# Will this change to a Trainium2 kernel pass its check?

The kernel runs 3 model parts in a row (tinystar, lstm, stablelm) on the 8 cores of one Trainium2 chip. It is written with Tile and Bass and kept as a source tree under src/, which a build step joins into one file. The check builds it, runs it in the instruction-level simulator with the race detector on, and compares the outputs with a reference. The source before the change passes.

## The change

~~~diff
--- a/src/common/consts.py
+++ b/src/common/consts.py
@@ -10,8 +10,7 @@
         self.core = region.take("core_col", [P, 1], F32)
         self.minus_half = region.take("minus_half", [P, 1], F32)
         ident32 = self.ident32 = region.take("ident32", [P, P], F32)
-        scratch = arena.region("ring")
-        count = scratch.take("count8", [P, 8], F32)
+        count = region.take("count8", [P, 8], F32)
         self.pid = nc.partition_id()
         self.spark = region.take("spark", [P, 1], F32)
         self.loaded = lanes.dma()
--- a/src/duet.py
+++ b/src/duet.py
@@ -68,25 +68,23 @@
     def pieces(self):
         low, high = (0, 1), (2, 3)
         return (
-            (self.second_drive, self.by_step(2), self.by_step(3), self.own_inputs(0), self.drive(1, low), self.turn(2), self.late(3),
-             self.columns, self.warm(4)),
-            (self.turn(2), self.own_inputs(1), self.late(3), self.drive(1, high), self.warm(6)),
-            (self.product(0), self.first_rows, self.by_step(4), self.by_step(5), self.turn(1), self.late(3), self.turned_rows(0),
-             self.drive(2, low), self.turn(3), self.warm(2)),
-            (self.drive(2, high), self.warm(4), self.turn(1), self.statistics, self.own_inputs(2), self.late(3)),
-            (self.by_step(6), self.by_step(7), self.turn(2), self.late(3), self.qkv(0), self.drive(3, low), self.turn(2)),
-            (self.drive(3, high), self.turn(3), self.own_inputs(3), self.late(3), self.turn(1), self.qkv(1), self.rotate),
-            (self.product(1), self.queries, self.turn(2), self.late(3), self.scores(0), self.turned_rows(1), self.turn(2), self.decode.prepare,
-             self.scores(1), self.rows(0)),
-            (self.product(2), self.exp, self.turn(4), self.late(3), self.rows(1), self.scores(2), self.weigh(0), self.weigh(1),
-             self.turned_rows(2), self.scores(3), self.rows(2, 3), self.spread(0), self.spread(1)),
+            (self.second_drive, self.by_step(2), self.by_step(3), self.own_inputs(0), self.turn(2), self.late(3), self.drive(1, low), self.warm(2)),
+            (self.drive(1, high), self.by_step(4), self.by_step(5), self.own_inputs(1), self.turn(2), self.late(3), self.drive(2, low),
+             self.columns),
+            (self.product(0), self.first_rows, self.turn(3), self.late(3), self.turned_rows(0), self.drive(2, high), self.turn(1), self.warm(2)),
+            (self.statistics, self.by_step(6), self.by_step(7), self.late(3), self.own_inputs(2), self.drive(3, low)),
+            (self.qkv(0), self.turn(4), self.late(3), self.own_inputs(3), self.drive(3, high)),
+            (self.turn(4), self.late(3), self.qkv(1), self.rotate, self.qkv(2)),
+            (self.product(1), self.queries, self.decode.prepare, self.late(3), self.scores(0), self.turned_rows(1), self.scores(1), self.rows(0)),
+            (self.late(3), self.product(2), self.exp, self.rows(1), self.scores(2), self.weigh(0), self.weigh(1), self.turned_rows(2),
+             self.scores(3), self.rows(2, 3), self.spread(0), self.spread(1)),
         )
     def sends(self):
         ls, sl, gather = self.ls, self.sl, self.exchange.gather
         inputs = lambda n: lambda: start.send_inputs(ls, self.exchange, n)
         rows = lambda i: lambda: self.outputs.rows(self.exchange, ls, i)
         tokens = lambda: self.outputs.tokens(self.exchange, ls)
-        return ((inputs(4),), (inputs(5),), (lambda: gather(sl.x[:], ls.first[:]), inputs(6)), (inputs(7),), (rows(0),), (), (rows(1),),
+        return ((inputs(4), inputs(5)), (inputs(6),), (lambda: gather(sl.x[:], ls.first[:]), inputs(7)), (), (rows(0),), (), (rows(1),),
                 (rows(2), tokens))
     def run(self, outputs):
         self.outputs = outputs
@@ -106,7 +104,7 @@
                 norm.power(lanes, c, sl, self.exchange.cc.last_trigger)
                 with Section(lanes, "centre") as s:
                     self.turned(s)
-                    self.turn(3)(s)
+                    self.turn(4)(s)
         self.mix()
         for half in range(2):
             self.exchange.gather(sl.mixall[half][:].rearrange("p r u b -> p r (u b)"), sl.mixt[half][:].rearrange("p u b -> p (u b)"))
@@ -126,19 +124,18 @@
             self.stream.pump(s, len(self.stream.loads) - self.stream.sent)
             d.weigh(s, 2)
             d.weigh(s, 3)
-            self.qkv(2)(s)
+            d.mix(s, 0)
             d.new_weights(s, 0)
             d.spread(s, 2)
-            d.mix(s, 0)
-            d.spread(s, 3)
             d.mix(s, 1)
-            d.new_weights(s, 1)
             d.take(s, 0)
             d.take(s, 1)
+            d.spread(s, 3)
             self.product(3)(s)
             d.finish(s, 0)
             self.turned_rows(3)(s)
             d.mix(s, 2)
+            d.new_weights(s, 1)
             d.mix(s, 3)
             d.take(s, 2)
             d.take(s, 3)
--- a/src/schedule.py
+++ b/src/schedule.py
@@ -30,8 +30,8 @@
     w_back, w_in, h0a, h0b, c0, *rest = lstm_load.loads(ins, c, ls)
     start = [c0.over(slots[6]), h0a.over(slots[0]), h0b.over(slots[1]), *rest]
     heads = [*(half.over(slots[0]) for half in w_q), *(half.over(slots[1]) for half in w_k)]
-    return [*first, *second[:9], w_back, w_in, *second[9:], *keys[0], *keys[1], *start, *heads, *(half for pair in keys[2:] for half in pair), *w_v,
-            *values[:12], *w_o, *values[12:]]
+    return [*first, *second[:9], w_back, w_in, *keys[0], *keys[1], second[9], keys[2][0], second[10], keys[2][1], *start, *heads,
+            *(half for pair in keys[3:] for half in pair), *w_v, *values[:12], *w_o, *values[12:]]
 def run(tc, ins, outs):
     nc = tc.nc
     arena, lanes = Arena(nc), Lanes(tc, DMAS)
@@ -46,6 +46,6 @@
     buffers = [*(t[:] for t in (*ts.kvall, *ls.xt, *ls.state, sl.x, *sl.mixall, *sl.y2all)), *outputs.buffers()]
     with Exchange(tc, SENDS, buffers) as exchange:
         hand_over = lambda s, ready: lstm_start.turned(s, arena, c, ls, ready)
-        tinystar.run(lanes, arena, c, ts, stream, exchange, ins, vectors, ls.y0, hand_over)
+        tinystar.run(lanes, arena, c, ts, stream, exchange, ins, vectors, ls.y0, lambda s: keys.turn(s, 8), hand_over)
         Duet(lanes, arena, c, ls, sl, keys, stream, exchange, ins, vectors).run(outputs)
 
--- a/src/tinystar/ffn.py
+++ b/src/tinystar/ffn.py
@@ -44,7 +44,7 @@
                                                 bias=p.vec[l][:, B_UP + t:B_UP + t + 1]))
         groups.append(n)
     return groups
-def run(lanes, arena, c, p, l, stream, loads, y=None, tail=None):
+def run(lanes, arena, c, p, l, stream, loads, y=None, spare=None, tail=None):
     pairs = arena.pairs
     with Section(lanes, f"out{l}") as s:
         c.table(s, Act.Gelu_apprx_tanh)
@@ -65,6 +65,8 @@
         s.done(s.pe, p.ht, p.xn, pairs[0], pairs[2], pairs[3])
         s.done(s.act, p.ht, p.hid, p.vec[l], pairs[0], pairs[2], pairs[3])
         stream.pump(s, loads[1])
+        if spare:
+            spare(s)
         downs = [p.slots.take() for _ in range(4)]
         counts = residual(s, arena, c, p, l, p.hid, downs, D, lambda k: s.pe.wait(s.act, groups[k // 4]), y)
         if tail:
--- a/src/tinystar/layers.py
+++ b/src/tinystar/layers.py
@@ -1,18 +1,18 @@
 from src.tinystar import attend, ffn, project, start
 from src.tinystar.config import E, LAYERS
-def run(lanes, arena, c, p, stream, exchange, ins, vectors, y, tail):
+def run(lanes, arena, c, p, stream, exchange, ins, vectors, y, spare, tail):
     gap = start.run(lanes, arena, c, p, stream, ins, vectors)
     for l in range(LAYERS):
         project.run(lanes, arena, c, p, l, stream, (1, 2)[l])
         exchange.gather(p.kvall[l][:], p.kv[:])
         if l == 0:
             start.later(lanes, arena, c, p, ins, gap, vectors)
-        attend.run(lanes, arena, c, p, l, stream, (6, 5)[l])
+        attend.run(lanes, arena, c, p, l, stream, (6, 9)[l])
         if l == 0:
             start.second_vectors(lanes, arena, c, p)
             lanes.nc.gpsimd.memset(p.qt[E:E + 1, :, :], 0.0)
         if l == 0:
             ffn.run(lanes, arena, c, p, l, stream, (1, 5, 0))
         else:
-            ffn.run(lanes, arena, c, p, l, stream, (1, 13, 0), y, tail)
+            ffn.run(lanes, arena, c, p, l, stream, (1, 13, 0), y, spare, tail)
 
~~~

## Review

The change reorders pieces in duet.py and reorders loads in schedule.py. How are the pieces and the turns of src/duet.py laid out before the change?

~~~text
$ cat -n src/duet.py | sed -n '1,80p'
1	from src.common import norm
2	from src.common.order import Section
3	from src.common.types import Act
4	from src.common.warm import warm
5	from src.lstm import cell, project, start, steps
6	from src.lstm.config import EARLY
7	from src.stablelm import attend, heads, load, output
8	class Duet:
9	    def __init__(self, lanes, arena, c, ls, sl, keys, stream, exchange, ins, vectors):
10	        self.lanes, self.arena, self.c, self.ls, self.sl, self.stream, self.exchange = lanes, arena, c, ls, sl, stream, exchange
11	        self.keys, self.decode = keys, attend.Decode(lanes.nc, arena, c, sl)
12	        self.own, self.vectors, self.ins = lanes.dma(), vectors, ins
13	    def turn(self, n):
14	        return lambda s: self.keys.turn(s, n)
15	    def pump(self, n):
16	        return lambda s: self.stream.pump(s, n)
17	    def late(self, n):
18	        def piece(s):
19	            s.sp.wait(s.dve, s.dve.n)
20	            self.stream.pump(s, n)
21	        return piece
22	    def drive(self, i, quarters, step=(0, 1)):
23	        return lambda s: cell.drive(s, self.arena, self.c, self.ls, i, quarters, step)
24	    def second_drive(self, s):
25	        s.pe.wait(s.dve, s.dve.n)
26	        self.drive(0, range(4), (1,))(s)
27	    def columns(self, s):
28	        load.columns(s, self.arena, self.c, self.sl, 4)
29	    def warm(self, n):
30	        def piece(s):
31	            warm(s, self.arena, 5, self.c.ident[:], self.ls.w_back[:, 0, :], n)
32	            s.done(s.pe, self.c.ident)
33	        return piece
34	    def by_step(self, n):
35	        return lambda s: s.give(("inputs", n // 2), s.dve, cell.by_step(s, s.dve, self.ls, n // 2, n % 2))
36	    def own_inputs(self, i):
37	        def piece(s):
38	            s.sp.wait(s.dve, s.dve.n)
39	            project.own_columns(s, self.c, self.ls, i, self.own)
40	        return piece
41	    def product(self, i):
42	        return lambda s: project.product(s, self.arena, self.c, self.ls, i, 7)
43	    def turned_rows(self, i):
44	        return lambda s: project.turned(s, self.arena, self.c, self.ls, i, 7)
45	    def first_rows(self, s):
46	        project.first_rows(s, self.arena, self.c, self.ls, 6)
47	    def statistics(self, s):
48	        heads.statistics(s, self.sl)
49	        load.own_input(s, self.c, self.sl, self.own)
50	    def turned(self, s):
51	        heads.turned(s, self.arena, self.c, self.sl)
52	    def qkv(self, part):
53	        return lambda s: heads.project(s, self.arena, self.c, self.sl, part)
54	    def rotate(self, s):
55	        heads.rotate(s, self.sl)
56	    def queries(self, s):
57	        heads.spread(s, self.arena, self.c, self.sl, self.decode)
58	    def scores(self, g):
59	        return lambda s: self.decode.scores(s, g)
60	    def rows(self, *groups):
61	        return lambda s: self.decode.rows(s, *groups)
62	    def exp(self, s):
63	        self.c.table(s, Act.Exp)
64	    def weigh(self, g):
65	        return lambda s: self.decode.weigh(s, g)
66	    def spread(self, g):
67	        return lambda s: self.decode.spread(s, g)
68	    def pieces(self):
69	        low, high = (0, 1), (2, 3)
70	        return (
71	            (self.second_drive, self.by_step(2), self.by_step(3), self.own_inputs(0), self.drive(1, low), self.turn(2), self.late(3),
72	             self.columns, self.warm(4)),
73	            (self.turn(2), self.own_inputs(1), self.late(3), self.drive(1, high), self.warm(6)),
74	            (self.product(0), self.first_rows, self.by_step(4), self.by_step(5), self.turn(1), self.late(3), self.turned_rows(0),
75	             self.drive(2, low), self.turn(3), self.warm(2)),
76	            (self.drive(2, high), self.warm(4), self.turn(1), self.statistics, self.own_inputs(2), self.late(3)),
77	            (self.by_step(6), self.by_step(7), self.turn(2), self.late(3), self.qkv(0), self.drive(3, low), self.turn(2)),
78	            (self.drive(3, high), self.turn(3), self.own_inputs(3), self.late(3), self.turn(1), self.qkv(1), self.rotate),
79	            (self.product(1), self.queries, self.turn(2), self.late(3), self.scores(0), self.turned_rows(1), self.turn(2), self.decode.prepare,
80	             self.scores(1), self.rows(0)),
~~~

The lines showed the pieces with keys.turn, stream.pump(3) and one dve wait per late, and product, columns and warm on fixed bank numbers 7, 4 and 5. How do the sends and run drive these pieces in the rest of the file?

~~~text
$ cat -n src/duet.py | sed -n '80,145p'
80	             self.scores(1), self.rows(0)),
81	            (self.product(2), self.exp, self.turn(4), self.late(3), self.rows(1), self.scores(2), self.weigh(0), self.weigh(1),
82	             self.turned_rows(2), self.scores(3), self.rows(2, 3), self.spread(0), self.spread(1)),
83	        )
84	    def sends(self):
85	        ls, sl, gather = self.ls, self.sl, self.exchange.gather
86	        inputs = lambda n: lambda: start.send_inputs(ls, self.exchange, n)
87	        rows = lambda i: lambda: self.outputs.rows(self.exchange, ls, i)
88	        tokens = lambda: self.outputs.tokens(self.exchange, ls)
89	        return ((inputs(4),), (inputs(5),), (lambda: gather(sl.x[:], ls.first[:]), inputs(6)), (inputs(7),), (rows(0),), (), (rows(1),),
90	                (rows(2), tokens))
91	    def run(self, outputs):
92	        self.outputs = outputs
93	        lanes, arena, c, ls, sl = self.lanes, self.arena, self.c, self.ls, self.sl
94	        for n in range(EARLY):
95	            start.send_inputs(ls, self.exchange, n, hold=n == 1)
96	        with Section(lanes, "start_state") as s:
97	            start.start_state(s, arena, c, ls)
98	            c.table(s, Act.Sigmoid)
99	            load.small(s, self.ins, sl, self.vectors)
100	            s.sp.wait(s.act, s.act.n)
101	            self.stream.pump(s, 3)
102	            self.keys.turn(s, 4)
103	        for n, (pieces, sends) in enumerate(zip(self.pieces(), self.sends())):
104	            steps.run(lanes, arena, c, ls, n, self.exchange, pieces, sends)
105	            if n == 3:
106	                norm.power(lanes, c, sl, self.exchange.cc.last_trigger)
107	                with Section(lanes, "centre") as s:
108	                    self.turned(s)
109	                    self.turn(3)(s)
110	        self.mix()
111	        for half in range(2):
112	            self.exchange.gather(sl.mixall[half][:].rearrange("p r u b -> p r (u b)"), sl.mixt[half][:].rearrange("p u b -> p (u b)"))
113	        outputs.rows(self.exchange, ls, 3)
114	        outputs.store_tokens()
115	        for i in range(4):
116	            outputs.store_rows(i)
117	        for half in range(2):
118	            output.run(lanes, arena, sl, half)
119	            rows = slice(half * 64, half * 64 + 64)
120	            self.exchange.to_first(sl.y2all[half][rows], sl.y2[rows], lambda r: sl.y2all[half][rows, r, :])
121	        for half in range(2):
122	            outputs.store_last(sl.y2all[half], half)
123	    def mix(self):
124	        d = self.decode
125	        with Section(self.lanes, "mix") as s:
126	            self.stream.pump(s, len(self.stream.loads) - self.stream.sent)
127	            d.weigh(s, 2)
128	            d.weigh(s, 3)
129	            self.qkv(2)(s)
130	            d.new_weights(s, 0)
131	            d.spread(s, 2)
132	            d.mix(s, 0)
133	            d.spread(s, 3)
134	            d.mix(s, 1)
135	            d.new_weights(s, 1)
136	            d.take(s, 0)
137	            d.take(s, 1)
138	            self.product(3)(s)
139	            d.finish(s, 0)
140	            self.turned_rows(3)(s)
141	            d.mix(s, 2)
142	            d.mix(s, 3)
143	            d.take(s, 2)
144	            d.take(s, 3)
145	            d.finish(s, 1)
~~~

In what order does src/schedule.py list the loads, and over which slots do they lie?

~~~text
$ cat -n src/schedule.py | sed -n '1,50p'
1	from src.common.arena import Arena
2	from src.common.consts import Consts
3	from src.common.exchange import Exchange
4	from src.common.order import Lanes
5	from src.common.stream import RING, Stream
6	from src.duet import Duet
7	from src.outputs import Outputs
8	from src.lstm import load as lstm_load
9	from src.lstm import start as lstm_start
10	from src.lstm.config import STEPS
11	from src.lstm.plan import Plan as LstmPlan
12	from src.stablelm import load as stablelm_load
13	from src.stablelm.keys import Keys
14	from src.stablelm.plan import Plan as StablelmPlan
15	from src.tinystar import layers as tinystar
16	from src.tinystar import load as tinystar_load
17	from src.tinystar.plan import Plan as TinystarPlan
18	SENDS = 2 + STEPS + STEPS + 1 + 1 + STEPS // 2 + 2 + 2
19	DMAS = RING + 4
20	def all_loads(ins, lanes, c, ts, ls, sl):
21	    first, second = tinystar_load.loads(ins, ts, 0), tinystar_load.loads(ins, ts, 1)
22	    first[0].by(lanes.act)
23	    halves = stablelm_load.cache(sl.raw, ins["stablelm_k_past"], 2)
24	    keys = [halves[i:i + 2] for i in range(0, len(halves), 2)]
25	    values = stablelm_load.cache(sl.values, ins["stablelm_v_past"], 2)
26	    w_q, w_k, w_v, w_o = stablelm_load.weights(ins, sl)
27	    slots = ts.slots.tensors
28	    for i, load in enumerate(values[12:]):
29	        load.over(sl.keys[i // 2])
30	    w_back, w_in, h0a, h0b, c0, *rest = lstm_load.loads(ins, c, ls)
31	    start = [c0.over(slots[6]), h0a.over(slots[0]), h0b.over(slots[1]), *rest]
32	    heads = [*(half.over(slots[0]) for half in w_q), *(half.over(slots[1]) for half in w_k)]
33	    return [*first, *second[:9], w_back, w_in, *second[9:], *keys[0], *keys[1], *start, *heads, *(half for pair in keys[2:] for half in pair), *w_v,
34	            *values[:12], *w_o, *values[12:]]
35	def run(tc, ins, outs):
36	    nc = tc.nc
37	    arena, lanes = Arena(nc), Lanes(tc, DMAS)
38	    ts, ls, sl = TinystarPlan(arena), LstmPlan(arena), StablelmPlan(arena)
39	    stream = Stream(lanes)
40	    def first(s, c):
41	        tinystar_load.first(s, ins, c, ts, lanes.dma())
42	    c = Consts(lanes, arena, first)
43	    outputs = Outputs(nc, outs, c.pid)
44	    stream.add(all_loads(ins, lanes, c, ts, ls, sl))
45	    keys, vectors = Keys(sl), lanes.dma()
46	    buffers = [*(t[:] for t in (*ts.kvall, *ls.xt, *ls.state, sl.x, *sl.mixall, *sl.y2all)), *outputs.buffers()]
47	    with Exchange(tc, SENDS, buffers) as exchange:
48	        hand_over = lambda s, ready: lstm_start.turned(s, arena, c, ls, ready)
49	        tinystar.run(lanes, arena, c, ts, stream, exchange, ins, vectors, ls.y0, hand_over)
50	        Duet(lanes, arena, c, ls, sl, keys, stream, exchange, ins, vectors).run(outputs)
~~~

The lines of src/duet.py name keys.turn, and src/schedule.py builds Keys(sl) from src/stablelm/keys.py. On what does one turn wait, and which tile does it write?

~~~text
$ cat -n src/stablelm/keys.py | sed -n '1,17p'
1	from src.common.types import F32
2	from src.stablelm.config import CHUNK
3	BLOCK = 4
4	class Keys:
5	    def __init__(self, p):
6	        self.p, self.next = p, 0
7	    def turn(self, s, n):
8	        for q in range(self.next, self.next + n):
9	            i, at = q * BLOCK // CHUNK, q * BLOCK % CHUNK
10	            raw, keys = self.p.raw[i], self.p.keys[i]
11	            s.arrived(s.dve, raw)
12	            s.dve.wait_self()
13	            src = raw[:, at:at + BLOCK, :].rearrange("p b n -> p (b n)").bitcast(F32)
14	            out = keys[:, at:at + BLOCK].rearrange("p b n t -> p (b n t)").bitcast(F32)
15	            s.give(("turned", keys.name), s.dve, s.dve.mark(s.lanes.nc.vector.transpose(out, src)))
16	            s.done(s.dve, raw, keys)
17	        self.next += n
~~~

The lines of src/schedule.py name Stream and RING from src/common/stream.py. How does pump issue loads, which semaphores do they use, and what waits precede a load placed over an older tile?

~~~text
$ cat -n src/common/stream.py | sed -n '1,45p'
1	RING = 10
2	class Load:
3	    def __init__(self, tensor, *copies, run=None):
4	        self.tensor, self.copies, self.names, self.run, self.lane = tensor, copies, [tensor.name], run, None
5	    def by(self, lane):
6	        self.lane = lane
7	        return self
8	    def over(self, *tensors):
9	        self.names += [t.name for t in tensors]
10	        return self
11	class Slots:
12	    def __init__(self, tensors):
13	        self.tensors, self.put, self.got = tensors, 0, 0
14	    def free(self, s, *tensors):
15	        s.hand(s.pe, *tensors)
16	        for t in tensors:
17	            s.give(t.name, s.pe)
18	    def load(self, view):
19	        self.put += 1
20	        t = self.tensors[(self.put - 1) % len(self.tensors)]
21	        return Load(t, (t[:], view), run=1536)
22	    def halves(self, low, high):
23	        load = self.load(low)
24	        half = load.tensor.shape[0] // 2
25	        return Load(load.tensor, (load.tensor[0:half], low), (load.tensor[half:], high), run=1536)
26	    def take(self):
27	        self.got += 1
28	        return self.tensors[(self.got - 1) % len(self.tensors)]
29	class Stream:
30	    def __init__(self, lanes):
31	        self.lanes = lanes
32	        self.rings = [lanes.dma() for i in range(RING)]
33	        self.loads, self.sent = [], 0
34	    def add(self, loads):
35	        self.loads += loads
36	    def pump(self, s, n=1):
37	        for load in self.loads[self.sent:self.sent + n]:
38	            lane, queue = self.rings[self.sent % RING], load.lane or s.sp
39	            queue.wait(lane, lane.n)
40	            s.claim(queue, *load.names)
41	            for out, in_ in load.copies:
42	                s.load(lane, out, in_, run=load.run, engine=queue.engine)
43	            s.hand(lane, load.tensor)
44	            s.arrivals.setdefault(load.tensor.name, []).append((lane, lane.n))
45	            self.sent += 1
~~~

The halves of keys[2] now stand beside second[9] and second[10] in the order of src/schedule.py. How do cache and weights in src/stablelm/load.py build these loads?

~~~text
$ cat -n src/stablelm/load.py | sed -n '1,43p'
1	import concourse.bass as bass
2	from src.common.stream import Load
3	from src.common.types import P, Alu
4	from src.stablelm.config import CHUNK, E, GROUPS, KT, OWN, PER
5	def small(s, ins, p, lane):
6	    act = s.lanes.nc.scalar
7	    for n, name in enumerate(("stablelm_g_a", "stablelm_b_a")):
8	        s.load(lane, p.rows[n * KT:(n + 1) * KT, :], ins[name].rearrange("(r p) -> r p", p=P), engine=act)
9	    for n, name in enumerate(("stablelm_b_q", "stablelm_b_k", "stablelm_b_v")):
10	        s.load(lane, p.bias[:, n * OWN:(n + 1) * OWN], ins[name].rearrange("(o n) -> o n", o=1), engine=act)
11	    for n, name in enumerate(("stablelm_cos", "stablelm_cos", "stablelm_sin", "stablelm_sin")):
12	        s.load(lane, p.cs16[:, n, :], ins[name][0:1, :].partition_broadcast(P).rearrange("p o n -> p (o n)"), engine=act)
13	    s.done(lane, p.rows, p.bias, p.cs16)
14	def columns(s, arena, c, p, bank):
15	    nc, n = s.lanes.nc, 2 * KT
16	    ps = arena.bank16(bank)[:, 0:n]
17	    k = s.pe.mark(nc.tensor.transpose(ps, p.rows[:], c.ident[0:n, 0:n]))
18	    s.dve.mark(nc.vector.tensor_copy(p.cs[:], p.cs16[:]))
19	    for h in range(2):
20	        rows = slice(h * E, (h + 1) * E)
21	        s.dve.mark(nc.vector.tensor_copy(p.stack[rows, :], c.ident[rows, rows]))
22	    s.dve.mark(nc.vector.memset(p.quarter[:], 0.0))
23	    s.dve.wait_self()
24	    s.dve.mark(nc.vector.tensor_scalar(p.cs[:, 2, :], p.cs[:, 2, :], -1.0, None, Alu.mult))
25	    for g in range(GROUPS):
26	        rows = slice(g * PER, (g + 1) * PER)
27	        s.dve.mark(nc.vector.tensor_copy(p.place[rows, :], c.ident[rows, rows]))
28	        s.dve.mark(nc.vector.memset(p.quarter[rows, g:g + 1], 1.0))
29	    s.dve.wait(s.pe, k)
30	    s.dve.mark(nc.vector.tensor_copy(p.vec[:], ps))
31	    s.done(s.pe, p.rows, arena.pairs[bank // 2])
32	    s.done(s.dve, p.vec, p.cs, p.cs16, p.stack, p.place, p.quarter, c.ident, arena.pairs[bank // 2])
33	def cache(tensors, src, parts=1):
34	    n = CHUNK // parts
35	    view = lambda b: src[b:b + n].rearrange("b h (hi lo) e -> (h hi) b (lo e)", lo=4)
36	    return [Load(t, (t[:, k * n:(k + 1) * n, :], view(CHUNK * i + k * n)), run=512) for i, t in enumerate(tensors) for k in range(parts)]
37	def weights(ins, p):
38	    view = lambda name, ks: ins["stablelm_w_" + name].rearrange("(k p) n -> p k n", p=P)[:, ks]
39	    halves = (slice(0, KT // 2), slice(KT // 2, KT))
40	    return [[Load(t, (t[:, ks], view(name, ks))) for ks in halves] for t, name in zip((*p.w, p.w_o), "qkvo")]
41	def own_input(s, c, p, lane):
42	    src = p.x[:].rearrange("b (q r) n -> b q (r n)", r=2)[:, bass.ds(c.pid % 4, 1), :]
43	    s.load(lane, p.xown[:], src.rearrange("b q n -> b (q n)"), p.xown, p.x)
~~~

The change passes spare, a keys.turn of 8, into src/tinystar/ffn.py. What runs on each engine before and after that point, and how many loads are pumped there?

~~~text
$ cat -n src/tinystar/ffn.py | sed -n '1,79p'
1	from src.common import norm
2	from src.common.order import Section
3	from src.common.types import P, Act, Alu
4	from src.common.warm import warm
5	from src.tinystar.config import B_M, B_UP, D, EPS, G_M, KT, PARTS
6	from src.tinystar.project import normed
7	UP_BANKS = (4, 5, 0, 1, 4, 5)
8	def residual(s, arena, c, p, l, lhs, weights, row, ready, y=None):
9	    nc, n, counts = s.lanes.nc, 6 * len(weights), []
10	    for h, part in enumerate(PARTS):
11	        out = arena.bank(2 + h)[:, 0:part.stop - part.start]
12	        for k in range(n):
13	            ready(k)
14	            s.arrived(s.pe, weights[k // 6])
15	            nc.tensor.matmul(out, lhsT=lhs[:, k, :], rhs=weights[k // 6][:, k % 6, part], start=k == 0, stop=False)
16	        bias = p.rows[l][:, row + part.start:row + part.stop]
17	        m = s.pe.mark(nc.tensor.matmul(out, lhsT=c.ones[:, 0:P], rhs=bias, start=False, stop=True))
18	        s.dve.wait(s.pe, m)
19	        counts.append(s.dve.mark(nc.vector.tensor_tensor(p.x[h][:] if y is None else y[:, part], p.x[h][:], out, Alu.add)))
20	        if y is None:
21	            s.dve.wait_self()
22	            s.dve.mark(nc.vector.bn_stats(p.st[:, h, :], p.x[h][:]))
23	    return counts
24	def up(s, arena, p, l, weights, tiles):
25	    nc, groups = s.lanes.nc, []
26	    for g, bank in enumerate(UP_BANKS):
27	        s.claim(s.pe, bank)
28	        if g >= 4:
29	            s.pe.wait(s.act, groups[g - 4])
30	        for i in range(4):
31	            t = 4 * g + i
32	            w = weights[t // 6][:, :, t % 6::6]
33	            for k in range(KT):
34	                s.pe.wait(*tiles[k])
35	                last = nc.tensor.matmul(arena.bank(bank)[:, i * P:(i + 1) * P], lhsT=w[:, k, :], rhs=p.ht[:, k, :], start=k == 0, stop=k == KT - 1)
36	            if i == 3 or t % 6 == 5:
37	                n = s.pe.mark(last)
38	            if t % 6 == 5:
39	                p.slots.free(s, weights[t // 6])
40	        s.act.wait(s.pe, n)
41	        for i in range(4):
42	            t = 4 * g + i
43	            n = s.act.mark(nc.scalar.activation(p.hid[:, t, :], arena.bank(bank)[:, i * P:(i + 1) * P], Act.Gelu_apprx_tanh,
44	                                                bias=p.vec[l][:, B_UP + t:B_UP + t + 1]))
45	        groups.append(n)
46	    return groups
47	def run(lanes, arena, c, p, l, stream, loads, y=None, tail=None):
48	    pairs = arena.pairs
49	    with Section(lanes, f"out{l}") as s:
50	        c.table(s, Act.Gelu_apprx_tanh)
51	        w_o = p.slots.take()
52	        residual(s, arena, c, p, l, p.mix, [w_o], 0, lambda k: None)
53	        warm(s, arena, 0, c.ident[:], w_o[:, 0, 0:512], 7)
54	        p.slots.free(s, w_o)
55	        stream.pump(s, loads[0])
56	        norm.finish_stats(s, p, EPS)
57	        s.done(s.pe, p.mix, p.rows[l], c.ones, pairs[1], c.ident)
58	        s.done(s.dve, pairs[1], *p.x)
59	    norm.power(lanes, c, p)
60	    with Section(lanes, f"ffn{l}") as s:
61	        tiles = normed(s, arena, c, p, l, G_M, B_M)
62	        s.done(s.dve, p.mv, p.xn)
63	        ups = [p.slots.take() for _ in range(4)]
64	        groups = up(s, arena, p, l, ups, tiles)
65	        s.done(s.pe, p.ht, p.xn, pairs[0], pairs[2], pairs[3])
66	        s.done(s.act, p.ht, p.hid, p.vec[l], pairs[0], pairs[2], pairs[3])
67	        stream.pump(s, loads[1])
68	        downs = [p.slots.take() for _ in range(4)]
69	        counts = residual(s, arena, c, p, l, p.hid, downs, D, lambda k: s.pe.wait(s.act, groups[k // 4]), y)
70	        if tail:
71	            tail(s, counts)
72	            s.done(s.dve, p.rstd)
73	        else:
74	            warm(s, arena, 0, c.ident[:], downs[3][:, 0, 0:512], 7)
75	            norm.finish_stats(s, p, EPS)
76	        p.slots.free(s, *downs)
77	        stream.pump(s, loads[2])
78	        s.done(s.pe, p.hid, p.rows[l], pairs[1], c.ident, c.ones)
79	        s.done(s.dve, p.ht, p.vec[l], pairs[1], pairs[3], *p.x)
~~~

The order in src/schedule.py takes tinystar_load.loads for both layers. How many loads does each layer have, and which slots do they fill in turn?

~~~text
$ cat -n src/tinystar/load.py | sed -n '1,54p'
1	import concourse.bass as bass
2	from src.common.stream import Load
3	from src.common.types import P, Alu
4	from src.tinystar.config import B_A, B_KV, B_M, B_Q, B_UP, D, E, G_A, G_M, HEADS, KT, SCALE
5	def first(s, ins, c, p, lane):
6	    view = ins["tinystar_x"].rearrange("(i c) d -> i c d", c=8)[:, bass.ds(c.pid, 1), :]
7	    return s.load(lane, p.tokens[:], view.rearrange("i c d -> i (c d)"), p.tokens)
8	def key_value_weights(ins, p, l):
9	    view = lambda name: ins[name][l, :, :].rearrange("(p k) n -> p k n", k=KT)
10	    return Load(p.wkv[l], (p.wkv[l][:, :, 0:E], view("tinystar_w_k")), (p.wkv[l][:, :, E:P], view("tinystar_w_v")))
11	def first_vectors(s, ins, p, l, lane, engine=None):
12	    load = lambda out, in_: s.load(lane, out, in_, engine=engine)
13	    for at, name in ((G_A, "g_a"), (B_A, "b_a")):
14	        load(p.vec16[l][:, at:at + KT], ins["tinystar_" + name][l, :].rearrange("(p k) -> p k", k=KT))
15	    heads = ins["tinystar_b_q"][l, :].rearrange("(h e) -> h e", e=E)
16	    for h, name in enumerate(("b_k", "b_v")):
17	        cols = slice(h * E, (h + 1) * E)
18	        load(p.vrows[l][0:HEADS, cols], heads)
19	        load(p.vrows[l][HEADS:HEADS + 1, cols], ins["tinystar_" + name][l:l + 1, :])
20	    s.done(lane, p.vrows[l], p.vec16[l])
21	def other_vectors(s, ins, p, l, lane):
22	    load = lambda out, in_: s.load(lane, out, in_)
23	    for at, name in ((G_M, "g_m"), (B_M, "b_m")):
24	        load(p.other16[l][:, at - G_M:at - G_M + KT], ins["tinystar_" + name][l, :].rearrange("(p k) -> p k", k=KT))
25	    up = ins["tinystar_b_up"][l, :].rearrange("(b p k) -> p b k", p=P, k=KT)
26	    load(p.other16[l][:, B_UP - G_M:].rearrange("p (b k) -> p b k", k=KT), up)
27	    for h, name in enumerate(("b_o", "b_down")):
28	        load(p.rows[l][0:1, h * D:(h + 1) * D], ins["tinystar_" + name][l:l + 1, :])
29	    s.done(lane, p.rows[l], p.other16[l])
30	def first_columns(s, arena, c, p, l, bank, lane):
31	    nc = s.lanes.nc
32	    n = HEADS + 1
33	    ps = arena.bank16(bank)[:, 0:n]
34	    s.pe.wait(lane, lane.n)
35	    k = s.pe.mark(nc.tensor.transpose(ps, p.vrows[l][:], c.ident[0:n, 0:n]))
36	    s.done(s.pe, p.vrows[l])
37	    s.dve.wait(lane, lane.n)
38	    s.dve.mark(nc.vector.tensor_copy(p.vec[l][:, 0:G_M], p.vec16[l][:]))
39	    s.dve.wait(s.pe, k)
40	    s.dve.mark(nc.vector.tensor_scalar(p.vec[l][:, B_Q:B_KV], ps[:, 0:HEADS], SCALE, None, Alu.mult))
41	    s.dve.mark(nc.vector.tensor_copy(p.vec[l][:, B_KV:B_KV + 1], ps[:, HEADS:n]))
42	    s.done(s.dve, p.vec[l], p.vec16[l])
43	def other_columns(s, p, l):
44	    s.dve.mark(s.lanes.nc.vector.tensor_copy(p.vec[l][:, G_M:B_Q], p.other16[l][:]))
45	    s.done(s.dve, p.vec[l], p.other16[l])
46	def blocks(ins, p, l):
47	    view = lambda name: ins[name][l, :, :].rearrange("(p k) n -> p k n", k=KT)
48	    up = view("tinystar_w_up")
49	    down = ins["tinystar_w_down"][l, :, :].rearrange("(b p k) n -> b p k n", p=P, k=KT)
50	    w_o = ins["tinystar_w_o"][l, :, :].rearrange("(u k e) n -> u e k n", u=2, e=E)
51	    loads = [p.slots.load(view("tinystar_w_q")), p.slots.halves(w_o[0], w_o[1])]
52	    return loads + [p.slots.load(up[:, :, b * D:(b + 1) * D]) for b in range(4)] + [p.slots.load(down[b]) for b in range(4)]
53	def loads(ins, p, l):
54	    return [key_value_weights(ins, p, l), *blocks(ins, p, l)]
~~~

The qkv parts, statistics, turned and rotate are in src/stablelm/heads.py. Which banks and tiles do they use, and how do they wait for one another?

~~~text
$ cat -n src/stablelm/heads.py | sed -n '1,80p'
1	from src.common import moves, norm
2	from src.common.types import P, Alu, Axis
3	from src.stablelm.config import BATCH, E, EPS, GROUPS, HEADS, KT, OWN, PER, ROT
4	def halves(p):
5	    x = p.x[:].rearrange("b r n -> b (r n)")
6	    return [x[:, h * 512:(h + 1) * 512] for h in range(2)]
7	def statistics(s, p):
8	    norm.stats(s, halves(p), p, EPS)
9	    s.done(s.dve, p.x)
10	def turned(s, arena, c, p):
11	    ready = [norm.centre(s, p.xn[:, h * 512:(h + 1) * 512], x, p) for h, x in enumerate(halves(p))]
12	    s.done(s.dve, p.mv, p.rstd, p.xn, p.x)
13	    for h, lane in enumerate((s.dve, s.act)):
14	        ps = arena.bank16(6 + h)
15	        n = norm.turn(s, c, 6 + h, ps, [p.xn[:, k * P:(k + 1) * P] for k in range(4 * h, 4 * h + 4)], ready[h])
16	        lane.wait(s.pe, n)
17	        for k in (*range(4 * h, 4 * h + 4), *range(8 + 4 * h, 12 + 4 * h)):
18	            i = k % 4
19	            norm.scale(s, lane, p.ht[:, k, :], ps[:, i * P:(i + 1) * P], p.vec[:, k:k + 1], p.vec[:, KT + k:KT + k + 1])
20	        s.give(6 + h, lane)
21	        s.done(lane, p.ht, p.vec, arena.pairs[3])
22	    s.done(s.pe, p.xn, c.ident, arena.pairs[3])
23	def project(s, arena, c, p, n):
24	    nc = s.lanes.nc
25	    bank, cols = 6 + n % 2, slice(n * OWN, (n + 1) * OWN)
26	    s.claim(s.pe, bank)
27	    ps = arena.bank(bank)[:, 0:OWN]
28	    for k in range(KT):
29	        nc.tensor.matmul(ps, lhsT=p.ht[:, k, :], rhs=p.w[n][:, k, :], start=k == 0, stop=False)
30	    k = s.pe.mark(nc.tensor.matmul(ps, lhsT=c.ones[:, 0:P], rhs=p.bias[:, cols], start=False, stop=True))
31	    s.give(p.w[n].name, s.pe, k)
32	    lane = s.dve if n % 2 else s.act
33	    s.give(bank, lane, moves.copy_after(s, lane, p.qkv[:, cols], ps, (s.pe, k)))
34	    s.hand(s.pe, p.ht)
35	    s.done(s.pe, p.w[n], p.bias, c.ones, arena.pairs[3])
36	    s.done(lane, p.qkv, arena.pairs[3])
37	def rotate(s, p):
38	    nc = s.lanes.nc
39	    x = p.qkv[:, 0:2 * OWN].rearrange("p (h t r) -> p h t r", h=2 * HEADS, r=ROT)[:, :, 0:2, :]
40	    a, b = (p.rot[:, i, :].rearrange("p (h t r) -> p h t r", t=2, r=ROT) for i in range(2))
41	    s.dve.wait_self()
42	    s.dve.mark(nc.vector.tensor_tensor(a, x, p.cs[:, 0:2, :].unsqueeze(1).to_broadcast([P, 2 * HEADS, 2, ROT]), Alu.mult))
43	    for t in range(2):
44	        one = p.cs[:, 2 + t:3 + t, :].to_broadcast([P, 2 * HEADS, ROT])
45	        s.dve.mark(nc.vector.tensor_tensor(b[:, :, t, :], x[:, :, 1 - t, :], one, Alu.mult))
46	    s.dve.wait_self()
47	    n = s.dve.mark(nc.vector.tensor_tensor(x, a, b, Alu.add))
48	    s.dve.wait_self()
49	    q, k = p.qkv[:, 0:OWN], p.qkv[:, OWN:2 * OWN]
50	    s.dve.mark(nc.vector.tensor_tensor(k, q, k, Alu.mult))
51	    s.dve.wait_self()
52	    s.dve.mark(nc.vector.tensor_reduce(p.stat[:, 7, :], k.rearrange("p (h e) -> p h e", e=E), axis=Axis.X, op=Alu.add))
53	    moves.copy_after(s, s.act, p.qd[:], q, (s.dve, n))
54	    s.done(s.dve, p.qkv, p.rot, p.cs, p.stat)
55	    s.done(s.act, p.qkv, p.qd)
56	def regroup(s, p, ps, values, out, picks, rows=slice(0, P)):
57	    nc, n = s.lanes.nc, rows.stop - rows.start
58	    spread = p.conv[:, picks, 0:n].rearrange("p (c j) -> p c j", j=PER)
59	    cols = n // PER
60	    first = rows.start // PER
61	    wide = values[:, first:first + cols].unsqueeze(2).to_broadcast([P, cols, PER])
62	    k = s.dve.mark(nc.vector.tensor_tensor(spread, wide, p.place[:].unsqueeze(1).to_broadcast([P, cols, PER]), Alu.mult))
63	    s.pe.wait(s.dve, k)
64	    k = s.pe.mark(nc.tensor.matmul(ps[rows, 0:GROUPS], lhsT=p.conv[:, picks, 0:n], rhs=p.quarter[:], start=True, stop=True))
65	    k = moves.copy_after(s, s.dve, out[rows], ps[rows, 0:GROUPS], (s.pe, k))
66	    s.done(s.pe, p.conv, p.quarter)
67	    s.done(s.dve, p.conv, p.place, p.stat)
68	    return k
69	def spread(s, arena, c, p, decode):
70	    cleared = s.dve.mark(s.lanes.nc.vector.memset(p.qx[:], 0.0))
71	    ps = arena.bank16(6)[:, 0:2 * P]
72	    s.claim(s.pe, 6)
73	    n = moves.turn(s, c, ps, [p.qd[:, t::2] for t in range(2)])
74	    for h, lane in enumerate((s.dve, s.act, s.dve, s.act)):
75	        rows = slice(h * PER, (h + 1) * PER)
76	        src = ps[rows].rearrange("p (t b) -> p t b", b=BATCH)
77	        s.give(6, lane, moves.copy_after(s, lane, p.qx[rows, :, h, :], src, (s.pe, n), (s.dve, cleared)))
78	        decode.note(s, lane, "queries")
79	        s.done(lane, p.qx, arena.pairs[3])
80	    s.claim(s.pe, 7)
~~~

Hazards: src/stablelm/heads.py project has no arrived for w_v, now read in step 5; key halves may move past turns; two hands of sl_ht now fall in one section. How many loads does src/tinystar/start.py pump?

~~~text
$ cat -n src/tinystar/start.py | sed -n '1,60p'
1	from src.common import moves, norm
2	from src.common.order import Section
3	from src.common.types import F32, P, Alu
4	from src.tinystar import load
5	from src.tinystar.config import E, EPS, NEG, PARTS, ROWS
6	def gaps(nc, gap):
7	    for g in range(P // ROWS):
8	        nc.gpsimd.iota(gap[ROWS * g:ROWS * (g + 1), :], [[-128, 2], [-1, 8], [-8, 16]], base=0, channel_multiplier=8,
9	                       allow_small_or_imprecise_dtypes=True)
10	def rows_beyond(s, p):
11	    nc = s.lanes.nc
12	    s.dve.mark(nc.vector.memset(p.qt[E:P, :, :], 0.0))
13	    s.dve.mark(nc.vector.memset(p.kt[E:P, :, :], 1.0))
14	    s.dve.mark(nc.vector.memset(p.vt[:, :, E:], 1.0))
15	    s.done(s.dve, p.qt, p.kt, p.vt)
16	def masks(s, arena, c, p, gap):
17	    nc = s.lanes.nc
18	    s.dve.mark(nc.vector.tensor_scalar(gap[:], gap[:], c.core[:, 0:1], 0.0, Alu.add, Alu.is_ge))
19	    s.dve.wait_self()
20	    n = s.dve.mark(nc.vector.tensor_scalar(p.mask[:], gap[:], 1.0, -NEG, Alu.subtract, Alu.mult))
21	    s.pe.wait(s.dve, n)
22	    ps = arena.bank16(6)[:, 0:2 * P]
23	    n = moves.turn(s, c, ps, [p.mask[:, j * P:(j + 1) * P] for j in range(2)])
24	    moves.copy_after(s, s.act, p.maskt[:].rearrange("p j n -> p (j n)"), ps, (s.pe, n))
25	    s.done(s.dve, gap, p.mask, c.core)
26	    s.done(s.act, p.maskt, arena.pairs[3])
27	    s.done(s.pe, arena.pairs[3])
28	def run(lanes, arena, c, p, stream, ins, vectors):
29	    nc = lanes.nc
30	    gap = arena.region("act", skip=36 * 1024).take("gap", [P, 2 * P], F32)
31	    gaps(nc, gap)
32	    with Section(lanes, "start") as s:
33	        load.first_vectors(s, ins, p, 0, vectors, nc.scalar)
34	        stream.pump(s, 2)
35	        rows_beyond(s, p)
36	        norm.stats(s, [p.tokens[:, part] for part in PARTS], p, EPS)
37	        for part, x in zip(PARTS, p.x):
38	            moves.copy(s, s.act, x[:], p.tokens[:, part])
39	        s.done(s.act, p.tokens, *p.x)
40	        s.done(s.dve, p.tokens)
41	        load.first_columns(s, arena, c, p, 0, 4, vectors)
42	        s.done(s.pe, arena.pairs[2], c.ident)
43	        s.done(s.dve, arena.pairs[2])
44	    return gap
45	def later(lanes, arena, c, p, ins, gap, vectors):
46	    with Section(lanes, "masks") as s:
47	        masks(s, arena, c, p, gap)
48	        load.other_vectors(s, ins, p, 0, vectors)
49	        load.first_vectors(s, ins, p, 1, vectors)
50	        load.other_vectors(s, ins, p, 1, vectors)
51	        s.done(s.pe, p.mask, c.ident)
52	def second_vectors(lanes, arena, c, p):
53	    with Section(lanes, "vectors") as s:
54	        load.other_columns(s, p, 0)
55	        load.other_columns(s, p, 1)
56	        load.first_columns(s, arena, c, p, 1, 5, Arrived())
57	        s.done(s.pe, arena.pairs[2], c.ident)
58	        s.done(s.dve, arena.pairs[2])
59	class Arrived:
60	    n = 0
~~~

The count of loads still open is that of start in src/schedule.py, which takes the rest from src/lstm/load.py. How many loads does that file return?

~~~text
$ cat -n src/lstm/load.py | sed -n '1,18p'
1	import concourse.bass as bass
2	from src.common.stream import Load
3	from src.common.types import P
4	from src.lstm.config import HID
5	def gate_columns(pid, w, src):
6	    view = src.rearrange("(k p) (g c u) -> p g c k u", p=P, g=4, c=8)
7	    return Load(w, *((w[:, :, q * P:(q + 1) * P], view[:, q, bass.ds(pid, 1), :, :].rearrange("p c k u -> p (c k) u")) for q in range(4)))
8	def own(pid, view):
9	    return view[:, bass.ds(pid, 1)]
10	def loads(ins, c, p):
11	    bias = ins["lstm_b_in"].rearrange("(o g c u) -> o g c u", o=1, g=4, c=8)
12	    b_in = Load(p.b_in, *((p.b_in[:, q * P:(q + 1) * P], bias[:, q, bass.ds(c.pid, 1), :].rearrange("o c u -> o (c u)")) for q in range(4)))
13	    c0 = own(c.pid, ins["lstm_c0"].rearrange("b (c u) -> b c u", c=8)).rearrange("b c u -> b (c u)")
14	    b_row = own(c.pid, ins["lstm_b_o"].rearrange("(o c n) -> o c n", o=1, c=8)).rearrange("o c n -> o (c n)")
15	    w_own = own(c.pid, ins["lstm_w_o"].rearrange("(k p) (c u) -> p c k u", p=P, c=8)).rearrange("p c k u -> p (c k) u")
16	    h0 = [Load(t, (t[:], ins["lstm_h0"][:, i * HID // 2:(i + 1) * HID // 2])) for i, t in enumerate(p.h0)]
17	    return [gate_columns(c.pid, p.w_back, ins["lstm_w_back"]), gate_columns(c.pid, p.w_in, ins["lstm_w_in"]), *h0, Load(p.c0, (p.c0[:], c0)),
18	            Load(p.b_row, (p.b_row[:], b_row)), b_in, Load(p.w_own, (p.w_own[:], w_own))]
~~~

src/tinystar/start.py pumps 2 and src/lstm/load.py lists 8, so w_v has places 50 and 51, sent in step 2. The pieces drive and by_step call src/lstm/cell.py, and the change moves drive(2), drive(3) and by_step(4) to earlier steps. Which banks do drive and the cell use, and which inputs and waits do they need?

~~~text
$ cat -n src/lstm/cell.py | sed -n '1,63p'
1	from src.common import moves
2	from src.common.types import P, Act, Alu
3	from src.lstm.config import CELL, FORGET, FT, IN, KT, OUT, SEQS
4	def gate(arena, i, t, q, n=1):
5	    bank = t if q < OUT else 1 - t
6	    return arena.bank(2 * (i % 2) + bank)[:, q * SEQS:(q + n) * SEQS]
7	def fold(s, p):
8	    both = p.w_in[:, 0:2, :]
9	    s.dve.mark(s.lanes.nc.vector.tensor_tensor(both, both, p.w_in[:, FT:KT, :], Alu.add))
10	    s.hand(s.dve, p.w_in)
11	def by_step(s, lane, p, i, t):
12	    src = p.xt[2 * i + t]
13	    view = src[:].rearrange("p r (f b) -> p f b r", f=FT)
14	    n = moves.copy(s, lane, p.xs[i][:, t].rearrange("p f (b r) -> p f b r", r=8), view)
15	    s.done(lane, p.xs[i], src)
16	    return n
17	def drive(s, arena, c, p, i, quarters, steps=(0, 1)):
18	    nc = s.lanes.nc
19	    s.claim(s.pe, ("inputs", i), ("gates", i % 2))
20	    for q in quarters:
21	        for t in steps:
22	            out = gate(arena, i, t, q)
23	            for k in range(FT):
24	                nc.tensor.matmul(out, lhsT=p.w_in[:, k, q * P:(q + 1) * P], rhs=p.xs[i][:, t, k, :], start=i > 0 and q == IN and k == 0, stop=False,
25	                                 skip_group_check=True)
26	            last = nc.tensor.matmul(out, lhsT=p.b_in[:, q * P:(q + 1) * P], rhs=c.ones[:, 0:SEQS], start=False, stop=False, skip_group_check=True)
27	    s.pe.mark(last)
28	    s.done(s.pe, p.w_in, p.b_in, p.xs[i], c.ones, arena.pairs[i % 2])
29	def back(s, arena, p, i, t, state):
30	    nc, counts = s.lanes.nc, []
31	    for q in range(4):
32	        for k in range(KT):
33	            last = nc.tensor.matmul(gate(arena, i, t, q), lhsT=p.w_back[:, k, q * P:(q + 1) * P], rhs=state[:, k, :],
34	                                    start=i + t == 0 and q in (IN, OUT) and k == 0, stop=k == KT - 1, skip_group_check=True)
35	            if (q, k) in ((IN, 0), (CELL, KT - 1), (OUT, KT - 1)):
36	                counts.append(s.pe.mark(last))
37	    s.done(s.pe, p.w_back, arena.pairs[i % 2])
38	    s.give(p.w_back.name, s.pe)
39	    return counts
40	def advance(s, arena, p, i, t, most, ready):
41	    nc = s.lanes.nc
42	    old, new = p.cell[t], p.cell[1 - t]
43	    flat = p.gate[:].rearrange("p q b -> p (q b)")
44	    s.act.wait(s.pe, most)
45	    sig = s.act.mark(nc.scalar.activation(flat[:, 0:CELL * SEQS], gate(arena, i, t, IN, 2), Act.Sigmoid))
46	    tan = s.act.mark(nc.scalar.activation(p.gate[:, CELL, :], gate(arena, i, t, CELL), Act.Tanh))
47	    s.dve.wait(s.act, sig)
48	    s.dve.mark(nc.vector.tensor_tensor(p.prod[:, 1, :], p.gate[:, FORGET, :], old[:], Alu.mult))
49	    s.dve.wait(s.act, tan)
50	    s.dve.mark(nc.vector.tensor_tensor(p.prod[:, 0, :], p.gate[:, IN, :], p.gate[:, CELL, :], Alu.mult))
51	    s.dve.wait_self()
52	    n = s.dve.mark(nc.vector.tensor_tensor(new[:], p.prod[:, 0, :], p.prod[:, 1, :], Alu.add))
53	    s.act.wait(s.pe, ready)
54	    out = s.act.mark(nc.scalar.activation(p.gate[:, OUT, :], gate(arena, i, t, OUT), Act.Sigmoid))
55	    s.give(("gates", i % 2), s.act, out)
56	    s.done(s.act, arena.pairs[i % 2])
57	    s.act.wait(s.dve, n)
58	    n = s.act.mark(nc.scalar.activation(p.prod[:, 0, :], new[:], Act.Tanh))
59	    s.dve.wait(s.act, n)
60	    s.hand(s.act, p.gate, p.prod, new)
61	    s.dve.mark(nc.vector.tensor_tensor(p.send[t][:], p.gate[:, OUT, :], p.prod[:, 0, :], Alu.mult))
62	    s.hand(s.dve, p.send[t])
63	    s.hand(s.dve, p.gate, p.prod, *p.cell, skip=1)
~~~

The handing of one tensor, sl_ht, at two counts stays unanswered and is weighed as open.

## Verdict

1. Loads: pumps 2+1+6+1+5+0+2+9+1+13+0 give 40 before start_state, then 3 there and 3 per step.
2. Keys[2] has places 27 and 29, keys[3] to keys[7] 40 to 49; each is sent in a section before its turn.
3. w_v (50, 51), for which project has no arrived, goes in step 2, before qkv(2) in step 5. The bank 6 of qkv(2) is claimed.
4. Second[9] (26) still follows free(w_o); second[10] claims its slot.
5. Gates: drive(2) in step 1 and drive(3) in step 3 claim the credit of advance (cell.py lines 19 and 55), and IN precedes the other quarters. Inputs 4 to 7 are sent before their by_step.
6. Open: sl_ht handed at two counts in step 5.

Forecast: passes.

## The check

~~~text
tile_stack_tinystar_lstm_stablelm.py: 35 modules, 1618 lines
Relative error of output 0 in the simulator: 4.513e-03
Relative error of output 1 in the simulator: 4.838e-03
Relative error of output 2 in the simulator: 5.945e-03
1 passed
~~~

## What the pass rests on

The run passed with errors of 4.513e-03, 4.838e-03 and 5.945e-03. qkv(2) moved from mix to step 5, and project in src/stablelm/heads.py has no arrived for sl_wv, so the place of w_v carries weight. At which lines does the changed source now name w_v and qkv(2)?

~~~text
$ grep -rnE 'w_v|qkv\(2\)|sl_w\{n\}|p\.w\[n\]' src
src/main.py:4:    spec = {"stablelm_" + name: (None, EIGHT) for name in ("w_q", "w_k", "w_v", "w_o")}
src/duet.py:77:            (self.turn(4), self.late(3), self.qkv(1), self.rotate, self.qkv(2)),
src/tinystar/load.py:10:    return Load(p.wkv[l], (p.wkv[l][:, :, 0:E], view("tinystar_w_k")), (p.wkv[l][:, :, E:P], view("tinystar_w_v")))
src/schedule.py:26:    w_q, w_k, w_v, w_o = stablelm_load.weights(ins, sl)
src/schedule.py:34:            *(half for pair in keys[3:] for half in pair), *w_v, *values[:12], *w_o, *values[12:]]
src/stablelm/plan.py:16:        self.w = [arena.region("ring", skip=skip * KB).take(f"sl_w{n}", [P, KT, OWN], BF16) for n, skip in (("q", 0), ("k", 9), ("v", 54))]
src/stablelm/heads.py:29:        nc.tensor.matmul(ps, lhsT=p.ht[:, k, :], rhs=p.w[n][:, k, :], start=k == 0, stop=False)
src/stablelm/heads.py:31:    s.give(p.w[n].name, s.pe, k)
src/stablelm/heads.py:35:    s.done(s.pe, p.w[n], p.bias, c.ones, arena.pairs[3])
~~~

The grep showed w_v at src/schedule.py line 34 ahead of values[:12], and qkv(2) at src/duet.py line 77 in step 5. Places 50 and 51 are sent in step 2. With w_v behind values[:12] they become 62 and 63, sent in step 6. Does the check then object to the read of sl_wv in step 5?

qkv(2) in step 5 reads sl_wv, and src/stablelm/heads.py project has no arrived for it, so its safety rests on w_v being sent in a section before step 5; standing ahead of values[:12] in the load order sends it in step 2. Behind the twelve value halves, w_v is sent in step 6 (places 62 and 63), after the matmuls of step 5 were issued. Those matmuls should then read bytes of ring offset 54 KB that were last written through ts_w6, as no write through sl_wv precedes them.

~~~diff
--- a/src/schedule.py
+++ b/src/schedule.py
@@ -31,7 +31,7 @@
     start = [c0.over(slots[6]), h0a.over(slots[0]), h0b.over(slots[1]), *rest]
     heads = [*(half.over(slots[0]) for half in w_q), *(half.over(slots[1]) for half in w_k)]
     return [*first, *second[:9], w_back, w_in, *keys[0], *keys[1], second[9], keys[2][0], second[10], keys[2][1], *start, *heads,
-            *(half for pair in keys[3:] for half in pair), *w_v, *values[:12], *w_o, *values[12:]]
+            *(half for pair in keys[3:] for half in pair), *values[:12], *w_v, *w_o, *values[12:]]
 def run(tc, ins, outs):
     nc = tc.nc
     arena, lanes = Arena(nc), Lanes(tc, DMAS)
~~~

Bad read: the simulator likely stops at the qkv(2) matmul of src/stablelm/heads.py line 29 in step 5, with sl_wv reported as uninitialized or potentially conflicting with ts_w6.

~~~text
tile_stack_tinystar_lstm_stablelm.py: 35 modules, 1618 lines
E   concourse.bass_interp.WorkerFailure: Worker process crashed during simulation: 1 (exit code 1), 2 (exit code 1), 3 (exit code 1), 4 (exit code 1), 5 (exit code 1), 6 (exit code 1), 7 (exit code 1), 8 (exit code 1)
E   Worker 1 raised RuntimeError: Attempt to read data for sbuf tensor timed_kernel/sl_wv_190 (id: 103) accessed memory that's potentially conflicting with
E     - timed_kernel/ts_w6_138 (debug: Some(OpDebugInfo(OpDebugInfoData { op_name: None, tensorizer_id: None, filename: Some("tile_stack_tinystar_lstm_stablelm.py"), lineno: Some(40), bass_funcname: Some("common_arena__Arena.place"), kernel_name: Some("test_tile_stack_tinystar_lstm_stablelm:timed_kernel"), 
E    [len(self.mem_ids) = 166]
E   caused by RuntimeError: in instruction I-3010: OpDebugInfo(OpDebugInfoData { op_name: None, tensorizer_id: None, filename: Some("tile_stack_tinystar_lstm_stablelm.py"), lineno: Some(499), bass_funcname: Some("stablelm_heads__project"), kernel_name: Some("test_tile_stack_tinystar_lstm_stablelm:timed_kernel"), 
E   (The other workers' errors are in this exception's `raised`, and on stderr.)
1 failed
~~~

## Why

The change moves qkv(2), which reads sl_wv, from the mix section to step 5 in src/duet.py. In src/stablelm/heads.py, project calls no arrived for that tile. What keeps the read good is the load order in src/schedule.py: w_v stands ahead of values[:12], at places 50 and 51, and is pumped in step 2. The run with w_v behind values[:12], at places 62 and 63 and so pumped in step 6, failed: in project, the read of sl_wv met memory potentially conflicting with ts_w6. That bears out the place of w_v; the runs do not isolate the key turns, gate credits or two hands of sl_ht. In these runs, the read of sl_wv held where its load was pumped in an earlier section and failed where it was pumped in a later one.

Read before the verdict: src/duet.py:1-80, src/duet.py:80-145, src/schedule.py:1-50, src/stablelm/keys.py:1-17, src/common/stream.py:1-45, src/stablelm/load.py:1-43, src/tinystar/ffn.py:1-79, src/tinystar/load.py:1-54, src/stablelm/heads.py:1-80, src/tinystar/start.py:1-60, src/lstm/load.py:1-18, src/lstm/cell.py:1-63.
